# Will this change to a Trainium2 kernel pass its check?

The kernel runs 3 model parts in a row (nomic, lumina, bloom560) on the 8 cores of one Trainium2 chip. It is written with Tile and Bass and kept as a source tree under src/, which a build step joins into one file. The check builds it, runs it in the instruction-level simulator with the race detector on, and compares the outputs with a reference. The source before the change passes.

## The change

~~~diff
--- a/src/bloom560/cache.py
+++ b/src/bloom560/cache.py
@@ -39,4 +39,7 @@
         for h in range(HEADS):
             pe.transpose(env, t[h * 64 : (h + 1) * 64, c, :], env.stream.take("b.k")[:, b, h, c, :])
     pe.copy(env, "act" if b % 2 else "dve", keys(env, b), t[:])
+def spare(env):
+    k, v = (env.stream.take(n)[:].rearrange("p b h c e -> p (b h c e)") for n in ("b.k", "b.v"))
+    return [x.rearrange("p (o c) -> p o c", o=8) for x in (k[:, 0:4096], k[:, 4096:8192], v[:, 0:4096])]
 
--- a/src/bloom560/chain.py
+++ b/src/bloom560/chain.py
@@ -1,6 +1,6 @@
 from src.bloom560 import attend, ffn, norm, qkv, tokens
 from src.bloom560.config import B_A, B_M, G_A, G_M
-def steps(env, first):
+def steps(env, block):
     state = {}
     def center(x, x_bf):
         state["c"] = norm.center(env, x, x_bf)
@@ -10,9 +10,8 @@
         state["x_bf"] = ffn.project(env)
     x = lambda: env.sb("b.x")[:]
     return [
-        lambda: tokens.gate_up(env, first("gate"), first("up")),
-        lambda: tokens.partial(env, first("down")),
-        None,
+        lambda: tokens.gate_up(env, block("gate"), block("up")),
+        lambda: tokens.partial(env, block("down")),
         None,
         None,
         lambda: (tokens.finish(env), center(x(), x())),
@@ -23,7 +22,6 @@
         None,
         lambda: attend.flip(env),
         lambda: attend.values(env),
-        None,
         None,
         None,
         project,
--- a/src/bloom560/plan.py
+++ b/src/bloom560/plan.py
@@ -9,8 +9,8 @@
 def buffers():
     wide = [P, KC, B]
     return [
-        Buffer("b.k", [P, B, HEADS, C, 64], BF, L_ATT, L_FFN),
-        Buffer("b.v", [P, B, HEADS, C, 64], BF, L_ATT, L_FFN),
+        Buffer("b.k", [P, B, HEADS, C, 64], BF, L_ATT, L_OUT),
+        Buffer("b.v", [P, B, HEADS, C, 64], BF, L_ATT, L_OUT),
         Buffer("b.rows", [VECS, P], BF, L_ATT, L_FFN),
         Buffer("b.vec", [P, VECS], F32, L_ATT, L_OUT),
         Buffer("b.slope", [ROWS, 1], BF, L_ATT, L_FFN),
@@ -57,5 +57,5 @@
     wo = [Load(f"b.wo{i}", [P, 4, KC * P], BF, [(lambda t: t[:], rows_of(ins["bloom560_w_o"])[:, 4 * i : 4 * i + 4])]) for i in range(2)]
     up = Load("b.up", [P, KC, HIDDEN], BF, [(lambda t: t[:], rows_of(ins["bloom560_w_up"]))])
     down = Load("b.down", [P, HIDDEN // P, KC * P], BF, [(lambda t: t[:], rows_of(ins["bloom560_w_down"]))])
-    return [(3, wqkv), (6, wo[0]), (6, wo[1]), (7, up), (7, down)]
+    return [(2, wqkv), (3, wo[0]), (3, wo[1]), (4, up), (4, down)]
 
--- a/src/bloom560/tokens.py
+++ b/src/bloom560/tokens.py
@@ -9,7 +9,7 @@
     t = env.ps(plan.XT, [P, KC, B], F32, "b.xt")
     for k in range(KC):
         nc.tensor.transpose(t[:, k, :], x1[0:B, k * P : (k + 1) * P], ident[0:B, 0:B])
-    pe.copy(env, "act", msg[:].rearrange("p (k b) -> p k b", b=B), env.sb("l.hT")[:, :, 0:B])
+    pe.copy(env, "act", msg[:].rearrange("p (k b) -> p k b", b=B), env.sb("l.hT")[:, 0, :, 0:B])
     pe.copy(env, "act", env.sb("b.x1own")[:].rearrange("p (k b) -> p k b", b=B), t[:])
     p = "R p c -> S p R c"
     env.exchange.gather((env.sb("b.msgs")[:], msg[:], p), (env.sb("b.x1s")[:], env.sb("b.x1own")[:], p), stream="bloom")
--- a/src/common/exchange.py
+++ b/src/common/exchange.py
@@ -1,18 +1,53 @@
-from src.common.types import EVERYONE
+from concourse import mybir
+from concourse.libnrt import PhysicalAddress, get_dma_mask_from_physical, logical_to_physical_core_id
+from concourse.replica_groups import get_hbm_peer
+from src.common.types import CORES, EVERYONE
+POOL = [mybir.EngineType.Pool]
+ARMS = 256
+def core_of(arm, rank):
+    logical = arm.logical - arm.logical % CORES + rank
+    to = PhysicalAddress.from_phys(logical_to_physical_core_id(logical, arm.node_id_4, trn_type="TRN2"))
+    return to, get_dma_mask_from_physical(arm.pa.phys, to.phys)
 class Exchange:
     def __init__(self, env):
-        self.env, self.tc = env, env.tc
+        self.env, self.tc, self.serial = env, env.tc, 0
+    def _quiet(self, tile, quiet):
+        if quiet:
+            self.env.stream.hold_next(tile)
+    def _open(self, outs, stream):
+        return self.tc.collective(replica_groups=EVERYONE, shared_outs=outs, sems=1, stream=stream)
     def _send(self, moves, how, stream=None, quiet=False):
-        if quiet:
-            self.env.stream.hold_next(moves[0][0])
-        with self.tc.collective(replica_groups=EVERYONE, shared_outs=[d for d, _, _ in moves], sems=1, stream=stream) as cc:
-            (sem,) = cc.sems
+        outs = [d for d, _, _ in moves]
+        self._quiet(outs[0], quiet)
+        with self._open(outs, stream) as cc:
             total = 0
             for dst, src, pattern in moves:
-                total += cc.remote_dma_broadcast_einops(dst, src, remote_sem=sem, **{how: pattern})
-            cc.wait_inc(sem, total, acquire=[d for d, _, _ in moves])
+                total += cc.remote_dma_broadcast_einops(dst, src, remote_sem=cc.sems[0], **{how: pattern})
+            cc.wait_inc(cc.sems[0], total, acquire=outs)
     def gather(self, *moves, **how):
         self._send(moves, "repeat", **how)
     def scatter(self, *moves, **how):
         self._send(moves, "rearrange", **how)
+    def _alone(self):
+        self.serial += 1
+        return f"alone{self.serial}"
+    def swap(self, dst, src, quiet=False):
+        self._quiet(dst, quiet)
+        with self._open([dst], self._alone()) as cc:
+            for arm in self.tc.SwitchCoreId(POOL, n=ARMS // 2):
+                peer = get_hbm_peer(arm.pa)
+                cc.remote_dma(
+                    dst, src, remote_sem=cc.sems[0], pid=peer.peer_pid, routing_id=peer.peer_routing_id, dma_engine_mask=peer.peer_dma_mask
+                )
+            cc.wait_inc(cc.sems[0], 16, acquire=[dst])
+    def to_first(self, slots, src):
+        whole = [s for s in slots]
+        with self._open(whole, self._alone()) as cc:
+            for arm in self.tc.SwitchCoreId(POOL, n=ARMS):
+                rank = arm.logical % CORES
+                first, mask = core_of(arm, 0)
+                cc.remote_dma(slots[rank], src, remote_sem=cc.sems[0], pid=first.pnc, routing_id=first.rid, dma_engine_mask=mask)
+                if rank == 0:
+                    masks = [get_dma_mask_from_physical(core_of(arm, r)[0].phys, first.phys) for r in range(CORES)]
+                    cc.wait_inc(cc.sems[0], sum(m.bit_count() for m in masks), acquire=whole)
 
--- a/src/lumina/config.py
+++ b/src/lumina/config.py
@@ -2,6 +2,6 @@
 HEADS = 3
 NT, NR = 8, 8
 KC, KZ = 12, 6
-BLOCK = 512
+BLOCK, BLOCKS = 512, 4
 MODS = 6
 
--- a/src/lumina/ffn.py
+++ b/src/lumina/ffn.py
@@ -1,46 +1,57 @@
 from src.common import glu, pe
-from src.common.types import BF, F32, P
+from src.common.types import ALU, BF, F32, P
 from src.lumina import plan
-from src.lumina.config import BLOCK, HIDDEN, KC
-N = HIDDEN // BLOCK
-def product(env, b, name, role):
+from src.lumina.config import BLOCKS, D, KC
+OWN, OTHER = 0, 1
+def product(env, b, half, rows, name, role):
     w, hT = env.stream.take(f"l.{name}{b}"), env.sb("l.hT")
-    t = env.ps(role, [P, BLOCK], F32, f"l.{name}")
-    pe.accumulate(env, t[:], [(hT[:, k, :], w[:, k, :]) for k in range(KC)])
+    t = env.ps(role, [P, 2, rows.stop - rows.start, P], F32, f"l.{name}")
+    for j in range(2):
+        at = (2 * half + j) * P
+        pe.accumulate(env, t[:, j], [(w[:, k, at : at + P], hT[:, rows, k, :]) for k in range(KC)])
     return t
-def flip(env, b, hid):
-    t = env.ps(plan.HIDT, [P, 4, P], BF, "l.hidt")
-    for j in range(4):
-        pe.transpose(env, t[:, j, :], hid[:, j * P : (j + 1) * P])
-    hidT = env.arena.next("l.hidT")
-    pe.copy(env, "dve", hidT[:], t[:])
-    return hidT
-def down(env, b, hidT, y):
-    w = env.stream.take(f"l.down{b}")
-    order = [(k, j) for k in range(4) for j in range(3)] if b < N - 1 else [(k, j) for j in range(3) for k in range(4)]
+def hidden(env, b, half, rows, hidT, beside):
+    gate = product(env, b, half, rows, "gate", plan.GATE)
+    beside()
+    up = product(env, b, half, rows, "up", plan.UP)
+    n = rows.stop - rows.start
+    th, tmp = (env.arena.next(x)[:, :, 0:n] for x in ("l.th", "l.tmp"))
+    glu.gated(env, hidT[:, 2 * half : 2 * half + 2, rows], gate[:], up[:], th, tmp)
+    beside()
+def down(env, b, hidT, whose):
+    w, y, acc = env.stream.take(f"l.down{b}"), env.ps(plan.DOWN, [P, 3, 512], F32, "l.down"), env.arena.one("l.acc", whose)
+    order = [(k, j) for k in range(4) for j in range(3)] if b < BLOCKS - 1 else [(k, j) for j in range(3) for k in range(4)]
     for k, j in order:
-        kk = 4 * b + k
-        env.nc.tensor.matmul(y[:, j, :], lhsT=hidT[:, k, :], rhs=w[:, k, j * 512 : (j + 1) * 512], start=kk == 0, stop=kk == 4 * N - 1)
-def run(env, beside):
-    y = env.ps(plan.DOWN, [P, 3, 512], F32, "l.down")
-    for b in range(N + 1):
-        if b < N:
-            gate = product(env, b, "gate", plan.GATE)
+        env.nc.tensor.matmul(y[:, j, :], lhsT=hidT[:, k, whose, :], rhs=w[:, k, j * 512 : (j + 1) * 512], start=k == 0, stop=k == 3)
+    flat = y[:].rearrange("p a b -> p (a b)")
+    if b == 0:
+        pe.copy(env, "act", acc[:], flat)
+    elif b < BLOCKS - 1:
+        env.nc.vector.tensor_tensor(out=acc[:], in0=acc[:], in1=flat, op=ALU.add)
+    elif whose == OTHER:
+        env.nc.vector.tensor_tensor(out=env.sb("l.give")[:], in0=acc[:], in1=flat, op=ALU.add)
+        env.exchange.swap(env.sb("l.got")[:], env.sb("l.give")[:])
+    return y
+def run(env, beside, prepare):
+    last, both = BLOCKS - 1, slice(0, 2)
+    older = None
+    for b in range(BLOCKS):
+        hidT = env.arena.next("l.hidT")
+        for half in range(2):
+            hidden(env, b, half, both if b < last else slice(OTHER, OTHER + 1), hidT, beside)
             if b:
-                env.stream.done(f"l.gate{b}")
-            beside()
-            up = product(env, b, "up", plan.UP)
-            if b:
-                env.stream.done(f"l.up{b}")
-            hid = env.arena.next("l.hid")
-            glu.gated(env, hid[:], gate[:], up[:], env.arena.next("l.th")[:], env.arena.next("l.tmp")[:])
-            beside()
-        if b:
-            down(env, b - 1, hidT, y)
-            if b > 1:
-                env.stream.done(f"l.down{b - 1}")
-            beside()
-        if b < N:
-            hidT = flip(env, b, hid)
-    return y
+                down(env, b - 1, older, (OTHER, OWN)[half])
+                beside()
+        if 0 < b < last:
+            env.stream.done(f"l.gate{b}")
+            env.stream.done(f"l.up{b}")
+        if b > 1:
+            env.stream.done(f"l.down{b - 1}")
+        older = hidT
+    down(env, last, older, OTHER)
+    beside()
+    for half in range(2):
+        hidden(env, last, half, slice(OWN, OWN + 1), older, beside)
+    prepare()
+    return down(env, last, older, OWN)
 
--- a/src/lumina/finish.py
+++ b/src/lumina/finish.py
@@ -1,14 +1,19 @@
-from src.common.types import ALU, BF, P
+from src.common.types import ALU, CORES
 from src.lumina.config import D
 W = D // 3
-def finish(env, ff):
-    v, y, x1, mod5 = env.nc.vector, env.sb("l.y"), env.sb("l.x1"), env.stream.take("l.mod5")
+def prepare(env):
+    v, acc, mod5 = env.nc.vector, env.arena.one("l.acc", 0), env.stream.take("l.mod5")
+    v.tensor_tensor(out=acc[:], in0=acc[:], in1=env.sb("l.got")[:], op=ALU.add)
+    v.tensor_tensor(out=acc[:], in0=acc[:], in1=mod5[:], op=ALU.mult)
+    v.tensor_tensor(out=acc[:], in0=acc[:], in1=env.sb("l.x1")[:], op=ALU.add)
+def finish(env, ff, spare):
+    v, y, acc, mod5 = env.nc.vector, env.sb("l.y"), env.arena.one("l.acc", 0), env.stream.take("l.mod5")
     for j in range(3):
         cols, t = slice(j * W, (j + 1) * W), env.arena.next("l.lnf")
         v.tensor_tensor(out=t[:], in0=ff[:, j, :], in1=mod5[:, cols], op=ALU.mult)
-        v.tensor_tensor(out=y[:, cols], in0=t[:], in1=x1[:, cols], op=ALU.add)
-        a = env.stream.take(f"l.all{j}")
-        env.exchange.gather((a[:], y[:, cols], "R p c -> S p R c"))
+        v.tensor_tensor(out=y[:, cols], in0=t[:], in1=acc[:, cols], op=ALU.add)
+        a = spare[j]
+        env.exchange.to_first([a[:, r, :] for r in range(CORES)], y[:, cols])
         for h in range(2):
             out = env.outs[1][512 * h : 512 * (h + 1), cols].rearrange("(o j) c -> j o c", j=64)
             env.nc.sync.dma_start(out=out, in_=a[64 * h : 64 * h + 64])
--- a/src/lumina/mix.py
+++ b/src/lumina/mix.py
@@ -39,5 +39,6 @@
         for k in range(KC // 2):
             at = (i * KC // 2 + k) * P
             pe.transpose(env, ps[:, k, :], h[:, at : at + P])
-        pe.copy(env, "act" if i else "dve", env.sb("l.hT")[:, i * KC // 2 : (i + 1) * KC // 2, :], ps[:])
+        pe.copy(env, "act" if i else "dve", env.sb("l.hT")[:, 0, i * KC // 2 : (i + 1) * KC // 2, :], ps[:])
+    env.exchange.swap(env.sb("l.hT")[:, 1], env.sb("l.hT")[:, 0])
 
--- a/src/lumina/plan.py
+++ b/src/lumina/plan.py
@@ -4,13 +4,13 @@
 from src.common.stages import L_ATT, L_FFN, L_MIX, L_OUT, L_QKV, N_FFN, N_LOAD, N_MIX, N_OUT
 from src.common.stream import Load
 from src.common.types import BF, F32, P
-from src.lumina.config import BLOCK, D, HEADS, HIDDEN, KC, KZ, MODS, NR, NT
+from src.lumina.config import BLOCK, BLOCKS, D, HEADS, HIDDEN, KC, KZ, MODS, NR, NT
 COND, MOD, BIAS, WIDE, WARM = (7, 1, 1), (0, 1, 1), (4, 2, 1), (6, 1, 1), (5, 1, 1)
 QKV, TR0 = (0, 2, 2), (6, 1, 2)
 ATT = {"s0": ((0, 1, 3), (3, 1, 3)), "s": ((0, 1, 1), (1, 1, 1)), "st": (2, 2, 2), "pv": (6, 2, 1), "tr": (0, 1, 1), "tr0": TR0}
 MIXT = (6, 1, 2)
 PROJ, ROWT = (0, 3, 1), (3, 1, 2)
-GATE, UP, HIDT, DOWN = (0, 1, 1), (1, 1, 1), (2, 1, 1), (3, 3, 1)
+GATE, UP, DOWN = (0, 1, 1), (1, 1, 1), (2, 3, 1)
 def buffers(last):
     w = 3 * HEADS * 64
     return attention.buffers("l.", NT, NR, HEADS, L_QKV, L_ATT) + [
@@ -42,11 +42,13 @@
         Buffer("l.h", [P, D], BF, L_MIX, L_MIX),
         Buffer("l.ln", [P, D], F32, L_MIX, L_MIX),
         Buffer("l.lnf", [P, D // 3], F32, L_OUT, L_OUT, copies=2),
-        Buffer("l.hT", [P, KC, P], BF, L_MIX, L_FFN),
-        Buffer("l.hid", [P, BLOCK], BF, L_FFN, L_FFN, copies=2),
-        Buffer("l.hidT", [P, BLOCK // P, P], BF, L_FFN, L_FFN, copies=2),
-        Buffer("l.th", [P, BLOCK], BF, L_FFN, L_FFN, copies=2),
-        Buffer("l.tmp", [P, BLOCK], F32, L_FFN, L_FFN, copies=2),
+        Buffer("l.hT", [P, 2, KC, P], BF, L_ATT, L_FFN),
+        Buffer("l.hidT", [P, BLOCK // P, 2, P], BF, L_FFN, L_FFN, copies=2),
+        Buffer("l.th", [P, 2, 2, P], BF, L_FFN, L_FFN, copies=2),
+        Buffer("l.tmp", [P, 2, 2, P], F32, L_FFN, L_FFN, copies=2),
+        Buffer("l.acc", [P, D], F32, L_FFN, L_OUT, copies=2),
+        Buffer("l.give", [P, D], BF, L_FFN, L_OUT),
+        Buffer("l.got", [P, D], BF, L_ATT, L_OUT),
         Buffer("l.y", [P, D], BF, L_OUT, last),
     ]
 def chunks(w, row, n):
@@ -59,7 +61,7 @@
         parts.append((lambda t, i=i: t[:, :, i * 192 : (i + 1) * 192], chunks(ins["lumina_w_" + n], 0, KC)))
     return out + [Load("l.wqkv", [P, KC, 3 * HEADS * 64], BF, parts)]
 def block_loads(env, i):
-    at = ((env.pid + i) % (HIDDEN // BLOCK)) * BLOCK
+    at = (env.pid % 2) * (HIDDEN // 2) + ((env.pid // 2 + i) % BLOCKS) * BLOCK
     out = []
     for n in ("gate", "up"):
         src = env.ins["lumina_w_" + n][:, bass.ds(at, BLOCK)].rearrange("(k p) c -> p k c", p=P)
@@ -76,16 +78,14 @@
     flat = mods[:, :].rearrange("(m c) p -> m (c p)", m=MODS)
     wide = [(lambda t, m=m: t[:, m - 2, :], flat[m, :].partition_broadcast(P)) for m in range(2, 5)]
     wide = [Load("l.wide", [P, 3, D], BF, wide, buffer="l.wide"), Load("l.mod5", [P, D], BF, [(lambda t: t[:], flat[5, :].partition_broadcast(P))], buffer="l.mod5")]
-    blocks = [block_loads(env, i) for i in range(HIDDEN // BLOCK)]
+    blocks = [block_loads(env, i) for i in range(BLOCKS)]
     use = blocks[0][0:2] + blocks[1][0:2] + blocks[0][2:]
     for i in range(2, len(blocks)):
         use += blocks[i][0:2] + blocks[i - 1][2:]
     use += blocks[-1][2:]
     use[4:4] = cache + wide
     for i, ld in beside:
-        at = use.index(blocks[i][1])
+        at = use.index(blocks[i][0]) if i < BLOCKS else use.index(blocks[-1][2])
         use[at:at] = [ld]
     return mods, out + use
-def last_loads():
-    return [Load(f"l.all{j}", [P, 8, D // 3], BF, []) for j in range(3)]
 
--- a/src/nomic/ffn.py
+++ b/src/nomic/ffn.py
@@ -20,7 +20,8 @@
     return y
 def up_extra(env, q):
     hT, hid = env.sb("n.hxT"), env.sb("n.hidx")
-    ps = [env.ps(role, [P, 2 * N, EXTRA], F32, tag) for role, tag in ((plan.X_GATE, "n.xgate"), (plan.X_UP, "n.xup"))]
+    roles = plan.X_LATE if q else plan.X_EARLY
+    ps = [env.ps(role, [P, 2 * N, EXTRA], F32, tag) for role, tag in zip(roles, ("n.xgate", "n.xup"))]
     for b in (2 * q, 2 * q + 1):
         w = env.stream.take(f"n.gu{b}")
         for i in range(2):
--- a/src/nomic/plan.py
+++ b/src/nomic/plan.py
@@ -10,7 +10,7 @@
 PROJ_MAIN, PROJ_EXTRA, ROWT, SHARE = (0, 2, 1), (7, 1, 1), (2, 1, 1), (6, 1, 1)
 GATE, UP, DOWN_MAIN = (0, 1, 2), (2, 1, 2), (4, 2, 1)
 ZT = (6, 1, 1)
-X_GATE, X_UP, X_DOWN = (0, 1, 2), (2, 1, 2), (4, 1, 1)
+X_EARLY, X_LATE, X_DOWN = ((6, 1, 1), (7, 1, 1)), ((0, 1, 2), (2, 1, 2)), (4, 1, 1)
 WO_PAD = 1536
 def buffers():
     seg = [segments.HEIGHT, D // segments.PARTS]
@@ -37,7 +37,7 @@
         Buffer("n.hT", [P, KC, MAIN], BF, N_MIX, N_FFN),
         Buffer("n.hxT", [P, KC, EXTRA], BF, N_FFN, L_QKV),
         Buffer("n.hid", [P, HIDDEN // P, MAIN], BF, N_FFN, N_FFN),
-        Buffer("n.hidx", [P, HIDDEN // P, EXTRA], BF, N_OUT, L_QKV),
+        Buffer("n.hidx", [P, HIDDEN // P, EXTRA], BF, N_FFN, L_QKV),
         Buffer("n.th", [P, 3, MAIN], BF, N_FFN, L_QKV, copies=2),
         Buffer("n.tmp", [P, 3, MAIN], F32, N_FFN, L_QKV, copies=2),
         Buffer("n.ym", [P, D], BF, N_OUT, L_MIX),
--- a/src/schedule.py
+++ b/src/schedule.py
@@ -28,7 +28,7 @@
 from src.nomic.config import HEADS, NR, NT
 LIMIT = 206 * 1024
 BY_HAND = {mybir.EngineType.PE, mybir.EngineType.DVE, mybir.EngineType.Activation}
-RING = 112 * 1024
+RING = 96 * 1024
 def run(env):
     with ExitStack() as stack:
         buffers = consts.buffers(LAST) + small.buffers(LAST) + segments.buffers(LAST) + attention.shared(HEADS, nconfig.ROWS, lconfig.ROWS, L_ATT) + [Buffer("ring", [P, RING // 2], BF, 0, LAST)]
@@ -47,7 +47,7 @@
         fold.tables_start(env)
         make_identity(env.nc, env.sb("l.identf")[:])
         env.mods, rest = lplan.loads(env, bplan.cache_loads(ins), bplan.loads(ins))
-        loads = lplan.early_loads(ins) + nplan.loads(ins) + rest + lplan.last_loads()
+        loads = lplan.early_loads(ins) + nplan.loads(ins) + rest
         env.stream = Stream(env, loads, "ring")
         env.stream.pump()
         with env.tc.manual_schedule(engines=BY_HAND):
@@ -71,7 +71,7 @@
         beside_nomic(env, b)
     rows.main_norm(env, nffn.down(env), env.sb("n.hm")[:], env.sb("n.ym")[:], 2)
     nfinish.hand_over(env, lconfig.EPS, env.sb("l.z"))
-    for q in range(4):
+    for q in range(1, 4):
         nffn.up_extra(env, q)
     y = nffn.down_extra(env)
     pe.warm(env, nplan.WARM, 14, "n.warm")
@@ -86,6 +86,7 @@
         nmix.flip_extra(env)
     if b == 4:
         modulate.widen(env, env.mods)
+        nffn.up_extra(env, 0)
 def lumina(env):
     att = attention.Attention(env, "l.", lconfig.NT, lconfig.NR, lconfig.HEADS, lplan.ATT, env.sb("l.mix"), 4)
     lqkv.run(env, att)
@@ -102,8 +103,8 @@
     tokens.send(env)
     feed_forward(env)
 def feed_forward(env):
-    steps = [None, None] + chain.steps(env, lambda n: env.stream.take(f"l.{n}0"))
-    last_use = {3: ("l.gate0", "l.up0"), 5: ("l.down0",)}
+    steps = [None] * 3 + chain.steps(env, lambda n: env.stream.take(f"l.{n}0"))
+    last_use = {4: ("l.gate0", "l.up0"), 10: ("l.down0",)}
     made = 0
     def beside():
         nonlocal made
@@ -114,7 +115,8 @@
             made += 1
             for n in last_use.get(made, ()):
                 env.stream.done(n)
-    lfinish.finish(env, lffn.run(env, beside))
+    y = lffn.run(env, beside, lambda: lfinish.prepare(env))
+    lfinish.finish(env, y, cache.spare(env))
     while made < len(steps):
         beside()
 
~~~

## Review

The diff moves buffer lifetimes in src/bloom560/plan.py (b.k, b.v to L_OUT) and the load positions in its last line. This look, taken from those hunks, asks which buffers of that file exist, with which shapes and lifetimes, and how the loads b.wo, b.up and b.down are placed.

~~~text
$ cat -n src/bloom560/plan.py | sed -n '1,61p'
1	from src.bloom560.config import B, C, HEADS, HIDDEN, KC, PAST, ROWS, VECS
2	from src.common.arena import Buffer
3	from src.common.stages import L_ATT, L_FFN, L_MIX, L_OUT
4	from src.common.stream import Load
5	from src.common.types import BF, F32, P
6	VEC, KFLIP = (6, 1, 1), (6, 1, 2)
7	XT, GATE, UP, DOWN, SUM, QKV = (7, 1, 1), (6, 1, 1), (7, 1, 1), (6, 1, 1), (6, 1, 1), (7, 1, 1)
8	SCORE, NEW, PT, PV, WIDE, OUT, YT = (6, 1, 1), (7, 1, 1), (7, 1, 1), (6, 1, 1), (7, 1, 1), (7, 1, 1), (7, 1, 1)
9	def buffers():
10	    wide = [P, KC, B]
11	    return [
12	        Buffer("b.k", [P, B, HEADS, C, 64], BF, L_ATT, L_FFN),
13	        Buffer("b.v", [P, B, HEADS, C, 64], BF, L_ATT, L_FFN),
14	        Buffer("b.rows", [VECS, P], BF, L_ATT, L_FFN),
15	        Buffer("b.vec", [P, VECS], F32, L_ATT, L_OUT),
16	        Buffer("b.slope", [ROWS, 1], BF, L_ATT, L_FFN),
17	        Buffer("b.alibi", [ROWS, PAST], F32, L_ATT, L_FFN),
18	        Buffer("b.sel", [ROWS, P], BF, L_ATT, L_FFN),
19	        Buffer("b.stack", [ROWS, B], BF, L_ATT, L_FFN),
20	        Buffer("b.qz", [P, B, ROWS], BF, L_ATT, L_FFN),
21	        Buffer("b.pz", [P, ROWS], BF, L_ATT, L_FFN),
22	        Buffer("b.msg", [P, 192], BF, L_MIX, L_FFN),
23	        Buffer("b.msgs", [P, 8, 192], BF, L_MIX, L_FFN),
24	        Buffer("b.x1own", [P, KC * B], F32, L_MIX, L_FFN),
25	        Buffer("b.x1s", [P, 8, KC * B], F32, L_MIX, L_FFN),
26	        Buffer("b.lhid", [P, 4, B], BF, L_FFN, L_FFN),
27	        Buffer("b.x", wide, BF, L_FFN, L_OUT),
28	        Buffer("b.f32", wide, F32, L_FFN, L_OUT, copies=6),
29	        Buffer("b.x1", wide, F32, L_FFN, L_OUT),
30	        Buffer("b.sq", wide, BF, L_FFN, L_OUT, copies=3),
31	        Buffer("b.h", wide, BF, L_FFN, L_OUT),
32	        Buffer("b.qkv", [P, 3, B], F32, L_FFN, L_FFN),
33	        Buffer("b.s", [ROWS, PAST + 1], F32, L_FFN, L_FFN, copies=2),
34	        Buffer("b.p", [ROWS, PAST + 1], BF, L_FFN, L_FFN),
35	        Buffer("b.pT", [P, C, ROWS], BF, L_FFN, L_FFN),
36	        Buffer("b.d", [ROWS, B], BF, L_FFN, L_FFN),
37	        Buffer("b.mix", [P, B], BF, L_FFN, L_FFN),
38	        Buffer("b.mixall", [P, 8, B], BF, L_FFN, L_FFN),
39	        Buffer("b.hid", [P, HIDDEN // P, B], BF, L_FFN, L_OUT),
40	        Buffer("b.part", wide, F32, L_FFN, L_OUT),
41	        Buffer("b.parts", [P, 8, KC * B], F32, L_FFN, L_OUT),
42	        Buffer("b.y", wide, BF, L_OUT, L_OUT),
43	        Buffer("b.out", [B, KC, P], BF, L_OUT, L_OUT),
44	    ]
45	def rows_of(w):
46	    return w.rearrange("(k p) c -> p k c", p=P)
47	def cache_loads(ins):
48	    out = []
49	    for n in "kv":
50	        src = ins[f"bloom560_{n}_past"].rearrange("b h (p c) e -> p b h (c e)", c=C)
51	        parts = [(lambda t, h=h: t[:, :, h].rearrange("p b c e -> p b (c e)"), src[:, :, h]) for h in range(HEADS)]
52	        out.append(Load(f"b.{n}", [P, B, HEADS, C, 64], BF, parts, buffer=f"b.{n}"))
53	    return out
54	def loads(ins):
55	    parts = [(lambda t, i=i: t[:, :, i * P : (i + 1) * P], rows_of(ins[f"bloom560_w_{n}"])) for i, n in enumerate("qkv")]
56	    wqkv = Load("b.wqkv", [P, KC, 3 * P], BF, parts)
57	    wo = [Load(f"b.wo{i}", [P, 4, KC * P], BF, [(lambda t: t[:], rows_of(ins["bloom560_w_o"])[:, 4 * i : 4 * i + 4])]) for i in range(2)]
58	    up = Load("b.up", [P, KC, HIDDEN], BF, [(lambda t: t[:], rows_of(ins["bloom560_w_up"]))])
59	    down = Load("b.down", [P, HIDDEN // P, KC * P], BF, [(lambda t: t[:], rows_of(ins["bloom560_w_down"]))])
60	    return [(3, wqkv), (6, wo[0]), (6, wo[1]), (7, up), (7, down)]
~~~

The lines showed that b.s, b.p, b.pT, b.mixall end in L_FFN, b.hid to b.out end in L_OUT, and b.parts begins in L_FFN. Since the diff drops None entries in chain.steps and grows the count of beside() calls, this look asks what each step does and how many there are.

~~~text
$ cat -n src/bloom560/chain.py | sed -n '1,40p'
1	from src.bloom560 import attend, ffn, norm, qkv, tokens
2	from src.bloom560.config import B_A, B_M, G_A, G_M
3	def steps(env, first):
4	    state = {}
5	    def center(x, x_bf):
6	        state["c"] = norm.center(env, x, x_bf)
7	    def scale(gain, bias):
8	        norm.scale(env, env.sb("b.h")[:], *state["c"], gain, bias)
9	    def project():
10	        state["x_bf"] = ffn.project(env)
11	    x = lambda: env.sb("b.x")[:]
12	    return [
13	        lambda: tokens.gate_up(env, first("gate"), first("up")),
14	        lambda: tokens.partial(env, first("down")),
15	        None,
16	        None,
17	        None,
18	        lambda: (tokens.finish(env), center(x(), x())),
19	        lambda: scale(G_A, B_A),
20	        None,
21	        lambda: qkv.run(env),
22	        lambda: attend.weights(env),
23	        None,
24	        lambda: attend.flip(env),
25	        lambda: attend.values(env),
26	        None,
27	        None,
28	        None,
29	        project,
30	        lambda: center(env.sb("b.x1")[:], state["x_bf"]),
31	        lambda: scale(G_M, B_M),
32	        None,
33	        lambda: ffn.up(env),
34	        lambda: ffn.down(env),
35	        None,
36	        None,
37	        lambda: ffn.finish(env),
38	    ]
~~~

The diff changes buffer lifetimes measured in stages; this look asks how src/common/arena.py, imported by the plan read above, gives addresses and whether two buffers with overlapping uses may share bytes.

~~~text
$ cat -n src/common/arena.py | sed -n '1,60p'
1	import random
2	from bisect import insort
3	from src.common.types import BANK, size_of
4	ALIGN = 64
5	class Buffer:
6	    def __init__(self, name, shape, dtype, first, last, copies=1):
7	        self.name, self.shape, self.dtype, self.first, self.last, self.copies = name, list(shape), dtype, first, last, copies
8	        self.size = -(-size_of(shape, dtype) // ALIGN) * ALIGN
9	        self.offset = None
10	    @property
11	    def total(self):
12	        return self.size * self.copies
13	    def overlaps(self, other):
14	        return self.first <= other.last and other.first <= self.last
15	def first_fit(order):
16	    placed, top = [], 0
17	    for b in order:
18	        at = 0
19	        for start, p in placed:
20	            if p.overlaps(b):
21	                if at + b.total <= start:
22	                    break
23	                at = max(at, start + p.total)
24	        insort(placed, (at, b), key=lambda x: x[0])
25	        top = max(top, at + b.total)
26	    return top, placed
27	def pack(buffers, limit, tries=300):
28	    rng, best = random.Random(1), None
29	    for i in range(tries):
30	        order = sorted(buffers, key=lambda b: -b.total * (rng.uniform(0.3, 1) if i else 1))
31	        best = min(best or (1 << 30, None), first_fit(order), key=lambda x: x[0])
32	        if best[0] <= limit:
33	            break
34	    assert best[0] <= limit, f"SBUF plan needs {best[0]} bytes of {limit}"
35	    for at, b in best[1]:
36	        b.offset = at
37	    return best[0]
38	class Arena:
39	    def __init__(self, stack, tc, buffers, limit):
40	        self.used = pack(buffers, limit)
41	        self.plan = {b.name: b for b in buffers}
42	        assert len(self.plan) == len(buffers), "two buffers have one name"
43	        self.sbuf = stack.enter_context(tc.sbuf_pool(name="arena", bufs=1))
44	        self.psum = stack.enter_context(tc.psum_pool(name="banks", bufs=1))
45	        self.turn, self.kept, self.serial = {}, {}, 0
46	    def fresh(self, name, copy=0, shape=None, dtype=None):
47	        b = self.plan[name]
48	        self.serial += 1
49	        return self.sbuf.tile(shape or b.shape, dtype or b.dtype, name=f"{name.replace('.', '_')}_{self.serial}", offset=b.offset + copy * b.size)
50	    def one(self, name, copy=0):
51	        if (name, copy) not in self.kept:
52	            self.kept[name, copy] = self.fresh(name, copy)
53	        return self.kept[name, copy]
54	    def next(self, name):
55	        i = self.turn.get(name, 0)
56	        self.turn[name] = (i + 1) % self.plan[name].copies
57	        return self.fresh(name, i)
58	    def bytes_at(self, name, offset, shape, dtype):
59	        b = self.plan[name]
60	        assert offset + size_of(shape, dtype) <= b.total, (name, offset, shape)
~~~

The steps list holds the attention, b.wo projection, up and down in fixed order, 25 entries before the change; arena.py first_fit may share bytes between buffers whose stage ranges do not meet, so a use outside its range may fall on another buffer's live bytes. From the hunks on src/schedule.py, this look asks how beside() consumes steps and last_use.

~~~text
$ cat -n src/schedule.py | sed -n '28,107p'
28	from src.nomic.config import HEADS, NR, NT
29	LIMIT = 206 * 1024
30	BY_HAND = {mybir.EngineType.PE, mybir.EngineType.DVE, mybir.EngineType.Activation}
31	RING = 112 * 1024
32	def run(env):
33	    with ExitStack() as stack:
34	        buffers = consts.buffers(LAST) + small.buffers(LAST) + segments.buffers(LAST) + attention.shared(HEADS, nconfig.ROWS, lconfig.ROWS, L_ATT) + [Buffer("ring", [P, RING // 2], BF, 0, LAST)]
35	        buffers += nplan.buffers() + lplan.buffers(LAST) + bplan.buffers()
36	        env.arena = Arena(stack, env.tc, buffers, LIMIT)
37	        env.pid = env.nc.partition_id()
38	        env.consts = Consts(env)
39	        attention.clear(env)
40	        env.exchange = Exchange(env)
41	        ins = env.ins
42	        att = attention.Attention(env, "n.", NT, NR, HEADS, nplan.ATT, env.sb("n.mix"), NT)
43	        nload.start(env)
44	        segments.start(env)
45	        modulate.start(env)
46	        nload.start_rows(env)
47	        fold.tables_start(env)
48	        make_identity(env.nc, env.sb("l.identf")[:])
49	        env.mods, rest = lplan.loads(env, bplan.cache_loads(ins), bplan.loads(ins))
50	        loads = lplan.early_loads(ins) + nplan.loads(ins) + rest + lplan.last_loads()
51	        env.stream = Stream(env, loads, "ring")
52	        env.stream.pump()
53	        with env.tc.manual_schedule(engines=BY_HAND):
54	            nomic(env, att)
55	            lumina(env)
56	def nomic(env, att):
57	    pe.warm(env, nplan.WARM, 12, "n.warm")
58	    nqkv.run(env, att)
59	    modulate.condition(env)
60	    att.run()
61	    nmix.send(env)
62	    modulate.own_part(env)
63	    fold.tables(env)
64	    fold.prepare(env)
65	    for c in range(lconfig.KZ):
66	        fold.weights(env, c)
67	    pe.warm(env, nplan.WARM, 12, "n.warm")
68	    nmix.project(env, lambda: beside_norm(env))
69	    for b in range(nffn.BLOCKS):
70	        nffn.up(env, b)
71	        beside_nomic(env, b)
72	    rows.main_norm(env, nffn.down(env), env.sb("n.hm")[:], env.sb("n.ym")[:], 2)
73	    nfinish.hand_over(env, lconfig.EPS, env.sb("l.z"))
74	    for q in range(4):
75	        nffn.up_extra(env, q)
76	    y = nffn.down_extra(env)
77	    pe.warm(env, nplan.WARM, 14, "n.warm")
78	    rows.extra_norm(env, y[:], env.sb("n.hx")[:], env.sb("n.yx")[:], 2)
79	def beside_norm(env):
80	    fold.bias(env)
81	    pe.warm(env, nplan.WARM, 6, "n.warm")
82	def beside_nomic(env, b):
83	    if b == 0:
84	        nmix.project_extra(env)
85	    if b == 2:
86	        nmix.flip_extra(env)
87	    if b == 4:
88	        modulate.widen(env, env.mods)
89	def lumina(env):
90	    att = attention.Attention(env, "l.", lconfig.NT, lconfig.NR, lconfig.HEADS, lplan.ATT, env.sb("l.mix"), 4)
91	    lqkv.run(env, att)
92	    env.stream.allow("b.k", "b.v")
93	    cache.start(env)
94	    nfinish.store(env)
95	    att.run()
96	    env.stream.allow("l.wide", "l.mod5")
97	    lmix.send(env)
98	    cache.tables(env)
99	    for b in range(16):
100	        cache.flip_keys(env, b)
101	    lmix.project(env, lambda: pe.warm(env, lplan.WARM, 26, "l.warm"))
102	    tokens.send(env)
103	    feed_forward(env)
104	def feed_forward(env):
105	    steps = [None, None] + chain.steps(env, lambda n: env.stream.take(f"l.{n}0"))
106	    last_use = {3: ("l.gate0", "l.up0"), 5: ("l.down0",)}
107	    made = 0
~~~

The lines showed steps with two leading None entries and last_use; the remaining feed_forward body was cut at line 107. From RING, allow and take in those lines and done in the diff, this look asks where src/common/stream.py implements the stream's methods.

~~~text
$ grep -rnE 'stream\.(take|done|allow|hold_next|pump)|def |hold_next|while made|made' src/common/stream.py
4:    def __init__(self, name, shape, dtype, parts, buffer=None, pad=0):
7:def place_in_ring(loads, size):
22:    def __init__(self, env, loads, ring):
28:    def pump(self):
38:    def _issue(self, ld, t, sem):
45:    def allow(self, *names):
48:    def hold_next(self, tile):
51:    def take(self, name):
54:    def done(self, name):
~~~

The grep pointed to src/common/stream.py lines 4 to 54. This look, following those definitions, asks how ring offsets are assigned and what a missing done does when RING shrinks to 96 KiB.

~~~text
$ cat -n src/common/stream.py | sed -n '1,62p'
1	from src.common.types import size_of
2	LANES = 10
3	class Load:
4	    def __init__(self, name, shape, dtype, parts, buffer=None, pad=0):
5	        self.name, self.shape, self.dtype, self.parts, self.buffer = name, list(shape), dtype, parts, buffer
6	        self.size = -(-size_of(shape, dtype) // 64) * 64 + pad
7	def place_in_ring(loads, size):
8	    at, laps, spans = 0, [], []
9	    for ld in loads:
10	        if ld.buffer:
11	            spans.append((0, 0))
12	            laps.append((0, []))
13	            continue
14	        if at + ld.size > size:
15	            at = 0
16	        over = [i for i, (a, b) in enumerate(spans) if a < at + ld.size and at < b]
17	        spans.append((at, at + ld.size))
18	        laps.append((at, over))
19	        at += ld.size
20	    return laps
21	class Stream:
22	    def __init__(self, env, loads, ring):
23	        self.env, self.loads, self.ring = env, loads, ring
24	        self.place = place_in_ring(loads, env.arena.plan[ring].total)
25	        self.index = {ld.name: i for i, ld in enumerate(loads)}
26	        self.tiles, self.finished, self.holds, self.allowed, self.issued = {}, set(), {}, set(), 0
27	        self.sems = [env.tc.alloc_semaphore(f"stream{i}") for i in range(LANES)]
28	    def pump(self):
29	        while self.issued < len(self.loads):
30	            ld, (at, over) = self.loads[self.issued], self.place[self.issued]
31	            if (ld.buffer and ld.name not in self.allowed) or any(i not in self.finished for i in over):
32	                return
33	            t = self.env.sb(ld.buffer) if ld.buffer else self.env.arena.bytes_at(self.ring, at, ld.shape, ld.dtype)
34	            if ld.parts:
35	                self._issue(ld, t, self.sems[self.issued % LANES])
36	            self.tiles[ld.name] = t
37	            self.issued += 1
38	    def _issue(self, ld, t, sem):
39	        sp = self.env.nc.sync
40	        with self.env.tc.tile_critical(name=f"stream_{ld.name}".replace(".", "_"), done={(sem, 16 * len(ld.parts)): [t]}):
41	            if ld.name in self.holds:
42	                sp.keepalive_nop([sp.lower_ap(self.holds[ld.name])])
43	            for dst, src in ld.parts:
44	                sp.dma_start(out=dst(t), in_=src).then_inc(sem, 16)
45	    def allow(self, *names):
46	        self.allowed |= set(names)
47	        self.pump()
48	    def hold_next(self, tile):
49	        if self.issued < len(self.loads):
50	            self.holds[self.loads[self.issued].name] = tile
51	    def take(self, name):
52	        assert name in self.tiles, f"{name} is not under way: the ring is at {self.loads[self.issued].name}"
53	        return self.tiles[name]
54	    def done(self, name):
55	        self.finished.add(self.index[name])
56	        self.tiles.pop(name)
57	        self.pump()
~~~

stream.py showed that loads are issued in list order, a ring load once every earlier load overlapping its span is finished and a load with its own buffer once allowed; take fails an assert on a load not yet issued. Offsets start again at 0 when a load does not fit in the ring, 98304 bytes after the change. This look, from the hunks on src/lumina/plan.py, asks the sizes and order of the loads there and which buffers they meet.

~~~text
$ cat -n src/lumina/plan.py | sed -n '14,91p'
14	def buffers(last):
15	    w = 3 * HEADS * 64
16	    return attention.buffers("l.", NT, NR, HEADS, L_QKV, L_ATT) + [
17	        Buffer("l.cond", [P, 64], BF, N_LOAD, N_MIX),
18	        Buffer("l.rows", [KC, 2, P], BF, N_LOAD, N_MIX),
19	        Buffer("l.mod", [P, 9], F32, N_LOAD, N_MIX),
20	        Buffer("l.modall", [P, 8, 9], F32, N_LOAD, L_FFN),
21	        Buffer("l.identf", [P, P], F32, N_LOAD, L_MIX),
22	        Buffer("l.mod0", [P, KC], BF, N_MIX, L_QKV),
23	        Buffer("l.modrows", [MODS * KC, P], BF, N_FFN, N_FFN),
24	        Buffer("l.modf", [P, MODS * KC], F32, N_MIX, N_FFN),
25	        Buffer("l.wide", [P, 3, D], BF, L_MIX, L_MIX),
26	        Buffer("l.mod5", [P, D], BF, L_MIX, L_OUT),
27	        Buffer("l.wf", [P, KZ, w], BF, N_MIX, L_QKV),
28	        Buffer("l.brow", [1, w], BF, N_MIX, L_QKV),
29	        Buffer("l.fold", [P, w], BF, N_MIX, N_FFN, copies=2),
30	        Buffer("l.angles", [P, 2, NR, 32], BF, N_LOAD, N_FFN),
31	        Buffer("l.gains", [P, 2, 64], BF, N_LOAD, N_FFN),
32	        Buffer("l.cc", [P, NR, 2, 64], BF, N_MIX, L_QKV),
33	        Buffer("l.ss", [P, NR, 2, 64], BF, N_MIX, L_QKV),
34	        Buffer("l.z", [P, 8, KZ, P], BF, N_OUT, L_QKV),
35	        Buffer("l.raw", [P, 2, 2, HEADS, 64], BF, L_QKV, L_QKV, copies=2),
36	        Buffer("l.sq", [P, 2, 2, HEADS, 64], BF, L_QKV, L_QKV, copies=2),
37	        Buffer("l.rope", [P, 4, HEADS, 64], BF, L_QKV, L_QKV, copies=2),
38	        Buffer("l.mix", [P, NT, HEADS * 64], BF, L_ATT, L_MIX),
39	        Buffer("l.send", [P, 8, 2, P], BF, L_ATT, L_MIX),
40	        Buffer("l.recv", [P, 2, 8, P], BF, L_ATT, L_MIX),
41	        Buffer("l.x1", [P, D], F32, L_MIX, L_OUT),
42	        Buffer("l.h", [P, D], BF, L_MIX, L_MIX),
43	        Buffer("l.ln", [P, D], F32, L_MIX, L_MIX),
44	        Buffer("l.lnf", [P, D // 3], F32, L_OUT, L_OUT, copies=2),
45	        Buffer("l.hT", [P, KC, P], BF, L_MIX, L_FFN),
46	        Buffer("l.hid", [P, BLOCK], BF, L_FFN, L_FFN, copies=2),
47	        Buffer("l.hidT", [P, BLOCK // P, P], BF, L_FFN, L_FFN, copies=2),
48	        Buffer("l.th", [P, BLOCK], BF, L_FFN, L_FFN, copies=2),
49	        Buffer("l.tmp", [P, BLOCK], F32, L_FFN, L_FFN, copies=2),
50	        Buffer("l.y", [P, D], BF, L_OUT, last),
51	    ]
52	def chunks(w, row, n):
53	    return w[row : row + n * P, :].rearrange("(k p) c -> p k c", p=P)
54	def early_loads(ins):
55	    mod = ins["lumina_w_mod"]
56	    out = [Load(f"l.wmod{i}", [P, 2, 9 * P], BF, [(lambda t: t[:], chunks(mod, 2 * i * P, 2))]) for i in range(KC // 2)]
57	    parts = []
58	    for i, n in enumerate(("k", "q", "v")):
59	        parts.append((lambda t, i=i: t[:, :, i * 192 : (i + 1) * 192], chunks(ins["lumina_w_" + n], 0, KC)))
60	    return out + [Load("l.wqkv", [P, KC, 3 * HEADS * 64], BF, parts)]
61	def block_loads(env, i):
62	    at = ((env.pid + i) % (HIDDEN // BLOCK)) * BLOCK
63	    out = []
64	    for n in ("gate", "up"):
65	        src = env.ins["lumina_w_" + n][:, bass.ds(at, BLOCK)].rearrange("(k p) c -> p k c", p=P)
66	        out.append(Load(f"l.{n}{i}", [P, KC, BLOCK], BF, [(lambda t: t[:], src)]))
67	    src = env.ins["lumina_w_down"][bass.ds(at, BLOCK), :].rearrange("(k p) c -> p k c", p=P)
68	    return out + [Load(f"l.down{i}", [P, 4, D], BF, [(lambda t: t[:], src)])]
69	def loads(env, cache, beside):
70	    wo = env.ins["lumina_w_o"].rearrange("(r q) c -> q r c", q=HEADS * 64)
71	    out = []
72	    for i in range(4):
73	        two = slice(2 * i, 2 * i + 2)
74	        out.append(Load(f"l.wo{i}", [P, 2, 2, D], BF, [(lambda t: t[:, 0], wo[0:P, two]), (lambda t: t[0:64, 1], wo[P:, two])]))
75	    mods = env.nc.dram_tensor("l_mods", [MODS * KC, P], BF)
76	    flat = mods[:, :].rearrange("(m c) p -> m (c p)", m=MODS)
77	    wide = [(lambda t, m=m: t[:, m - 2, :], flat[m, :].partition_broadcast(P)) for m in range(2, 5)]
78	    wide = [Load("l.wide", [P, 3, D], BF, wide, buffer="l.wide"), Load("l.mod5", [P, D], BF, [(lambda t: t[:], flat[5, :].partition_broadcast(P))], buffer="l.mod5")]
79	    blocks = [block_loads(env, i) for i in range(HIDDEN // BLOCK)]
80	    use = blocks[0][0:2] + blocks[1][0:2] + blocks[0][2:]
81	    for i in range(2, len(blocks)):
82	        use += blocks[i][0:2] + blocks[i - 1][2:]
83	    use += blocks[-1][2:]
84	    use[4:4] = cache + wide
85	    for i, ld in beside:
86	        at = use.index(blocks[i][1])
87	        use[at:at] = [ld]
88	    return mods, out + use
89	def last_loads():
90	    return [Load(f"l.all{j}", [P, 8, D // 3], BF, []) for j in range(3)]
~~~

lumina/plan.py showed blocks of 12288 bytes each for gate, up and down, and l.hT ending in L_FFN. After the change, 27 beside() calls precede the last down, against 26 entries, so the final bloom step may run before l.hT and l.hidT are finished. Open: b.y and b.out placement, ring, swap counts, PSUM banks 6 and 7. This look asks what ffn.finish allocates and when.

~~~text
$ cat -n src/bloom560/ffn.py | sed -n '1,60p'
1	from src.bloom560 import plan
2	from src.bloom560.config import B, B_DOWN, B_O, B_UP, HIDDEN, KC
3	from src.bloom560.norm import per_feature
4	from src.common import pe
5	from src.common.types import ACT, ALU, AX, BF, F32, P
6	CUBE, ROOT = 0.044715, 0.7978845608028654
7	def project(env):
8	    nc, m, x1 = env.nc, env.sb("b.mixall"), env.sb("b.x1")
9	    base, xb = env.arena.next("b.f32"), env.arena.next("b.sq")
10	    nc.vector.tensor_tensor(out=base[:], in0=env.sb("b.x")[:], in1=per_feature(env, B_O), op=ALU.add)
11	    w = [env.stream.take(f"b.wo{i}") for i in range(2)]
12	    ps = env.ps(plan.OUT, [P, KC, B], F32, "b.o")
13	    for j in range(KC):
14	        pe.accumulate(env, ps[:, j, :], [(w[r // 4][:, r % 4, j * P : (j + 1) * P], m[:, r, :]) for r in range(8)])
15	    for i in range(2):
16	        env.stream.done(f"b.wo{i}")
17	    nc.vector.tensor_tensor(out=x1[:], in0=ps[:], in1=base[:], op=ALU.add)
18	    nc.vector.tensor_copy(xb[:], x1[:])
19	    return xb
20	def up(env):
21	    nc, h, hid, n = env.nc, env.sb("b.h"), env.sb("b.hid"), HIDDEN // P
22	    w = env.stream.take("b.up")
23	    ps = env.ps(plan.UP, [P, n, B], F32, "b.upp")
24	    for j in range(n):
25	        pe.accumulate(env, ps[:, j, :], [(w[:, k, j * P : (j + 1) * P], h[:, k, :]) for k in range(KC)])
26	    env.stream.done("b.up")
27	    x, t = (env.arena.next("b.f32")[:, 0:n, :] for _ in range(2))
28	    nc.vector.tensor_tensor(out=x, in0=ps[:], in1=per_feature(env, B_UP, n), op=ALU.add)
29	    nc.vector.tensor_tensor(out=t, in0=x, in1=x, op=ALU.mult)
30	    nc.vector.tensor_scalar(out=t, in0=t, scalar1=CUBE, scalar2=1.0, op0=ALU.mult, op1=ALU.add)
31	    nc.vector.tensor_tensor(out=t, in0=t, in1=x, op=ALU.mult)
32	    nc.scalar.activation(out=t, in_=t, func=ACT.Tanh, scale=ROOT)
33	    nc.vector.scalar_tensor_tensor(out=t, in0=t, scalar=1.0, in1=x, op0=ALU.add, op1=ALU.mult)
34	    nc.vector.tensor_scalar(out=hid[:], in0=t, scalar1=0.5, scalar2=None, op0=ALU.mult)
35	def down(env):
36	    hid, part, n = env.sb("b.hid"), env.sb("b.part"), HIDDEN // P
37	    w = env.stream.take("b.down")
38	    ps = env.ps(plan.DOWN, [P, KC, B], F32, "b.downp")
39	    for j in range(KC):
40	        pe.accumulate(env, ps[:, j, :], [(w[:, k, j * P : (j + 1) * P], hid[:, k, :]) for k in range(n)])
41	    env.stream.done("b.down")
42	    pe.copy(env, "act", part[:], ps[:])
43	    env.exchange.gather((env.sb("b.parts")[:], part[:].rearrange("p k b -> p (k b)"), "R p c -> S p R c"), stream="bloom")
44	def finish(env):
45	    nc, y, out = env.nc, env.sb("b.y"), env.sb("b.out")
46	    base, total = (env.arena.next("b.f32") for _ in range(2))
47	    nc.vector.tensor_tensor(out=base[:], in0=env.sb("b.x1")[:], in1=per_feature(env, B_DOWN), op=ALU.add)
48	    nc.vector.reduce_sum(out=total[:].rearrange("p k b -> p (k b)"), in_=env.sb("b.parts")[:].rearrange("p r c -> p c r"), axis=AX.X)
49	    nc.vector.tensor_tensor(out=y[:], in0=total[:], in1=base[:], op=ALU.add)
50	    t = env.ps(plan.YT, [B, KC, P], BF, "b.yt")
51	    for k in range(KC):
52	        pe.transpose(env, t[:, k, :], y[:, k, :])
53	    pe.copy(env, "act", out[:], t[:])
54	    nc.gpsimd.dma_start(out=env.outs[2][:, :], in_=out[:].rearrange("b k p -> b (k p)"))
~~~

ffn.finish writes b.y, b.out, both L_OUT, and now likely runs at beside() call 26, before the last down. After the change the ring order is lplan.early_loads, nplan.loads, then the rest from lplan.loads; sizes of the nomic loads are missing. From nffn.up_extra and X_EARLY in the diff, this look asks which nomic loads are released where and what uses PSUM banks 6 and 7.

~~~text
$ grep -rnE 'Load\(|stream\.done|env\.ps\(|^[A-Z_, 0-9]+ = |^def |return \[|return load' src/nomic
src/nomic/mix.py:5:def send(env):
src/nomic/mix.py:11:        t = env.ps(plan.MIXT, [n, NT, P], BF, "n.mixt")
src/nomic/mix.py:18:def pairs(recv, wo, cols):
src/nomic/mix.py:20:    return [(of(a, k, g), wo[0:k, a * GROUPS + g, cols]) for g in range(GROUPS) for a, k in ((0, P), (1, 64))]
src/nomic/mix.py:21:def project(env, beside):
src/nomic/mix.py:23:    y = env.ps(plan.PROJ_MAIN, [MAIN, 2, 512], F32, "n.pm")
src/nomic/mix.py:28:    t = env.ps(plan.ROWT, [P, KC, MAIN], BF, "n.rowt")
src/nomic/mix.py:32:def project_extra(env):
src/nomic/mix.py:34:    y = env.ps(plan.PROJ_EXTRA, [segments.HEIGHT, 256], F32, "n.px")
src/nomic/mix.py:36:    env.stream.done("n.wo")
src/nomic/mix.py:38:def flip_extra(env):
src/nomic/mix.py:40:    t = env.ps(plan.SHARE, [P, 2, segments.HEIGHT], BF, "n.rowx")
src/nomic/config.py:1:ROWS, D, HIDDEN, EPS = 1280, 768, 3072, 1e-5
src/nomic/config.py:2:HEADS, GROUPS = 3, 4
src/nomic/config.py:3:MAIN, EXTRA = 128, 32
src/nomic/config.py:4:NT, NR = 5, 10
src/nomic/config.py:5:KC = D // 128
src/nomic/config.py:6:BLOCK = 384
src/nomic/config.py:7:FIRST = 256
src/nomic/rows.py:6:H = segments.HEIGHT
src/nomic/rows.py:7:def main_norm(env, y, x, out, i):
src/nomic/rows.py:14:def extra_norm(env, y, x, out, i):
src/nomic/rows.py:18:    segments.share_moments(env, env.ps(plan.SHARE, [H, 2], F32, "n.share")[:], t[:, 24:26], t[:, 28:29])
src/nomic/plan.py:7:QKV, XT, TR0, WARM = (0, 2, 2), (4, 1, 2), (6, 1, 2), (7, 1, 1)
src/nomic/plan.py:8:ATT = {"s0": ((0, 1, 2), (2, 2, 2)), "s": ((0, 1, 1), (1, 2, 1)), "st": (3, 2, 2), "pv": (7, 1, 1), "tr": (0, 1, 1), "tr0": TR0}
src/nomic/plan.py:9:MIXT = (5, 1, 2)
src/nomic/plan.py:10:PROJ_MAIN, PROJ_EXTRA, ROWT, SHARE = (0, 2, 1), (7, 1, 1), (2, 1, 1), (6, 1, 1)
src/nomic/plan.py:11:GATE, UP, DOWN_MAIN = (0, 1, 2), (2, 1, 2), (4, 2, 1)
src/nomic/plan.py:12:ZT = (6, 1, 1)
src/nomic/plan.py:13:X_GATE, X_UP, X_DOWN = (0, 1, 2), (2, 1, 2), (4, 1, 1)
src/nomic/plan.py:14:WO_PAD = 1536
src/nomic/plan.py:15:def buffers():
src/nomic/plan.py:48:def chunks(w, row, n):
src/nomic/plan.py:50:def loads(ins):
src/nomic/plan.py:52:    out = [Load("n.wo", [P, 2 * GROUPS, D], BF, [(lambda t: t[:, 0:GROUPS, :], wo[0:P]), (lambda t: t[0:64, GROUPS:, :], wo[P:])], pad=WO_PAD)]
src/nomic/plan.py:57:        out.append(Load(f"n.gu{b}", [P, 2, KC, BLOCK], BF, parts))
src/nomic/plan.py:59:        out.append(Load(f"n.down{b}", [P, 4, D], BF, [(lambda t: t[:], chunks(ins["nomic_w_down"], b * 512, 4))]))
src/nomic/finish.py:6:W = D // segments.PARTS
src/nomic/finish.py:7:def hand_over(env, eps, dest):
src/nomic/finish.py:12:    ps = env.ps(plan.ZT, [P, KC, P], BF, "n.ztp")
(61 lines in all)
~~~

The list ended before src/nomic/ffn.py, so where gu blocks are released is not shown; it shows bank roles 6 and 7 in PROJ_EXTRA, SHARE and ZT. arena.fresh gives tiles a fixed offset and bloom's finish may allocate over live L_FFN bytes. This look asks what the Tile library does with a tile whose fixed offset overlaps a live one.

~~~text
$ grep -rnE 'overlap|implicit.*release|released (tile|by)|use.after|stale|already released|evict' docs
(library or docs, not printed)
~~~

The grep pointed to docs/trainium-docs/programming-models/02-tile.md line 48: tiles placed by hand may overlap, and Tile adds waits at a tile's first write on tiles written earlier there. Following it, this look asks whether a later use of the older tile is then refused, cyclic or reads new bytes.

~~~text
$ cat -n docs/trainium-docs/programming-models/02-tile.md | sed -n '44,72p'
(library or docs, not printed)
~~~

02-tile.md line 48 showed that a tile's first write waits for the last use of tiles written earlier on its bytes; lines 62 to 63 name a compile deadlock; those lines did not show what shared_outs guarantees, which stays open. From src/schedule.py line 107, where the earlier output ended, this look asks whether beside() runs exactly one entry each time.

~~~text
$ cat -n src/schedule.py | sed -n '104,122p'
104	def feed_forward(env):
105	    steps = [None, None] + chain.steps(env, lambda n: env.stream.take(f"l.{n}0"))
106	    last_use = {3: ("l.gate0", "l.up0"), 5: ("l.down0",)}
107	    made = 0
108	    def beside():
109	        nonlocal made
110	        if made < len(steps):
111	            step = steps[made]
112	            if step:
113	                step()
114	            made += 1
115	            for n in last_use.get(made, ()):
116	                env.stream.done(n)
117	    lfinish.finish(env, lffn.run(env, beside))
118	    while made < len(steps):
119	        beside()
~~~

The lines confirmed one entry per beside() call. The changed list has 3 + 23 = 26 entries; the calls number 4 + 6 + 6 + 6 + 1 + 4 = 27, so bloom ffn.finish runs in call 26. Packed offsets and collective handshakes were not read and stay open. Does the build find a wait cycle there?

## Verdict

1. The change shortens the bloom chain to 3 + 23 = 26 entries, while lffn.run now calls beside() 27 times (4 + 3*6 + 1 + 4). schedule.py:108-116 runs one entry per call, so ffn.finish runs in call 26, inside the last own half.
2. Before, 27 entries met 2 + 7*3 + 1 = 24 calls; ffn.finish ran after lfinish, when the L_FFN tiles had had their last use.
3. b.y and b.out are declared L_OUT only (plan.py:42-43). arena.py:13-25 lets them share bytes with L_FFN-only buffers. After call 26 the up product still reads l.hT, gated writes l.hidT, and the last down reads it.
4. 02-tile.md:48: a tile's first write waits for the last use of tiles written earlier on its bytes. If b.y or b.out lies on the live l.hidT copy, DVE or Activation waits for the last down on PE, which itself needs the later gated work in the hand-made order: a cycle. The packed offsets were not computed, so the overlap is likely, not shown.
5. Block 0 weights: gate0 and up0 are released after entry 4, down0 after entry 10, both after their last use in call order.
6. Open: ring offsets at 96 KiB, with src/nomic/ffn.py unread; the wait counts of swap and to_first; the handshake on b.k and b.v; banks 6 and 7 for up_extra(0). None outweighs step 4.

Forecast: deadlock.

## The check

~~~text
tile_stack_nomic_lumina_bloom560.py: 43 modules, 1556 lines
E   concourse.bass_interp.DeadlockException: Deadlock detected!
E   Tile b_out_633_5188 (needed by I-5203, InstActivation from src/common/pe.py:11) is waiting for a slot of tag 'offset=156672 bytes=2048 bufs=1 align_bytes=32' of pool 'arena' (bufs=1); live tiles on the bytes of that tag's free slots: l_hidT_599_4628.
E   If tiles on the same bytes must be live at the same time, give one of them other bytes, for example with offset= or a larger ring window.
Core 0 deadlocked waiting for tile slot b_out_633_5188 (space=SB, bytes=262144, tag=Some("offset=156672 bytes=2048 bufs=1 align_bytes=32_arena_95")) in I-5203
(cores stuck: [0]; every core's waits and its program are in check.log)
1 failed
~~~

## Finding the cause

The build named b_out (Activation) waiting on live l_hidT_599 at offset 156672, so the overlap that was left open is real. The cure may be a lifetime from L_FFN, which needs 2304 more bytes there. From the buffers lists in src/schedule.py lines 34 to 35, this look asks which further buffers are live in L_FFN.

~~~text
$ grep -rnE 'Buffer\(.*(last|LAST|L_FFN|L_OUT|until|end)|^(ROWS|P|BANK|B|VECS|PAST|C|KC|HEADS|B, ).* = ' src/common
src/common/small.py:5:    return [Buffer("c.small", [P, WIDTH], F32, 0, last, copies=12)]
src/common/consts.py:5:    return [Buffer("c.ident", [P, P], BF, 0, last), Buffer("c.ones", [P, P], BF, 0, last), Buffer("c.wide", [P, 512], BF, 0, last)]
src/common/attention.py:10:    return [Buffer(f"att.{n}", [P, heads, w], BF, 0, last) for n, w in (("kT", keys), ("qT", queries), ("qA", queries))]
src/common/attention.py:16:        Buffer(pre + "kv", [P, nr, 2 * heads, A], BF, first, last),
src/common/attention.py:17:        Buffer(pre + "qn", [P, nt, heads, A], BF, first, last),
src/common/attention.py:18:        Buffer(pre + "PT", [P, nt * P], BF, last, last, copies=4),
src/common/exchange.py:5:POOL = [mybir.EngineType.Pool]
src/common/types.py:2:P = 128
src/common/types.py:3:CORES = 8
src/common/types.py:4:BF = mybir.dt.bfloat16
src/common/types.py:9:BANK = 2048
src/common/segments.py:3:ROWS, PARTS = 32, 3
src/common/segments.py:6:    return [Buffer("c.share", [HEIGHT, HEIGHT], F32, 0, last)]
~~~

The previous look lists shared buffers. Independently, the bloom shapes in src/bloom560/plan.py depend on ROWS, VECS, PAST, C and B; this look asks their values in src/bloom560/config.py so that bytes live in L_FFN can be summed.

~~~text
$ grep -rnE = src/bloom560/config.py
1:B, D, PAST, HEADS, HIDDEN, EPS = 16, 1024, 512, 2, 512, 1e-5
2:KC = D // 128
3:C = PAST // 128
4:ROWS = B * HEADS
5:G_A, B_A, B_O, G_M, B_M, B_DOWN, B_Q, B_K, B_V, B_UP, VECS = 0, 8, 16, 24, 32, 40, 48, 49, 50, 51, 55
~~~

Also from the buffers list in src/schedule.py: this look asks which nomic and segment buffers of src/nomic reach into L_FFN or later and so count in the same sum.

~~~text
$ grep -rnE 'Buffer\(' src/nomic
src/nomic/plan.py:18:        Buffer("n.xin", [P, NR, D], BF, N_LOAD, N_QKV),
src/nomic/plan.py:19:        Buffer("n.xT", [P, KC, ROWS], BF, N_LOAD, N_QKV),
src/nomic/plan.py:20:        Buffer("n.xmain", [P, D], BF, N_LOAD, N_MIX),
src/nomic/plan.py:21:        Buffer("n.xextra", seg, BF, N_LOAD, N_FFN),
src/nomic/plan.py:22:        Buffer("n.cc", [P, NR, 64], BF, N_LOAD, N_QKV),
src/nomic/plan.py:23:        Buffer("n.ss", [P, NR, 64], BF, N_LOAD, N_QKV),
src/nomic/plan.py:24:        Buffer("n.rope", [P, HEADS, 64], BF, N_QKV, N_QKV, copies=4),
src/nomic/plan.py:25:        Buffer("n.wqkv", [P, KC, 3 * HEADS * 64], BF, N_LOAD, N_QKV),
src/nomic/plan.py:26:        Buffer("n.mix", [P, NT, HEADS * 64], BF, N_ATT, N_MIX),
src/nomic/plan.py:27:        Buffer("n.sendm", [P, 8, 2, 64], BF, N_ATT, N_MIX),
src/nomic/plan.py:28:        Buffer("n.sendx", [P, 8, 2, 16], BF, N_ATT, N_MIX),
src/nomic/plan.py:29:        Buffer("n.recvm", [P, 2, 8, 64], BF, N_LOAD, N_MIX),
src/nomic/plan.py:30:        Buffer("n.recvx", [P, 2, 8, 16], BF, N_LOAD, N_FFN),
src/nomic/plan.py:31:        Buffer("n.vec", [P, 4, D], BF, N_LOAD, N_OUT),
src/nomic/plan.py:32:        Buffer("n.vecx", [seg[0], 4, seg[1]], BF, N_LOAD, L_QKV),
src/nomic/plan.py:33:        Buffer("n.hm", [P, D], BF, N_MIX, N_OUT),
src/nomic/plan.py:34:        Buffer("n.hx", seg, BF, N_FFN, L_QKV),
src/nomic/plan.py:35:        Buffer("n.ln", [P, D], F32, N_MIX, N_OUT),
src/nomic/plan.py:36:        Buffer("n.lnx", seg, F32, N_FFN, L_QKV),
src/nomic/plan.py:37:        Buffer("n.hT", [P, KC, MAIN], BF, N_MIX, N_FFN),
src/nomic/plan.py:38:        Buffer("n.hxT", [P, KC, EXTRA], BF, N_FFN, L_QKV),
src/nomic/plan.py:39:        Buffer("n.hid", [P, HIDDEN // P, MAIN], BF, N_FFN, N_FFN),
src/nomic/plan.py:40:        Buffer("n.hidx", [P, HIDDEN // P, EXTRA], BF, N_FFN, L_QKV),
src/nomic/plan.py:41:        Buffer("n.th", [P, 3, MAIN], BF, N_FFN, L_QKV, copies=2),
src/nomic/plan.py:42:        Buffer("n.tmp", [P, 3, MAIN], F32, N_FFN, L_QKV, copies=2),
src/nomic/plan.py:43:        Buffer("n.ym", [P, D], BF, N_OUT, L_MIX),
src/nomic/plan.py:44:        Buffer("n.yx", seg, BF, L_QKV, L_QKV),
src/nomic/plan.py:45:        Buffer("n.z", [P, D], BF, N_OUT, N_OUT),
src/nomic/plan.py:46:        Buffer("n.zT", [P, KC, P], BF, N_OUT, N_OUT),
~~~

src/common and src/nomic listed the shared and nomic buffers; those ending by L_ATT, L_QKV or L_MIX do not count in L_FFN. src/bloom560/config.py gives B 16 and KC 8, so b.y and b.out take 256 and 2048 bytes. This run asks whether a plan with both from L_FFN packs under LIMIT and passes.

The message names b_out_633, written by Activation in pe.copy, waiting for bytes of l_hidT_599, still live. The shortened chain in src/bloom560/chain.py makes 26 entries with the three leading None, and the new lffn.run calls beside() 27 times, so ffn.finish runs in call 26, within the last own half of L_FFN. src/bloom560/plan.py still gives b.out and b.y the range L_OUT only, so first_fit in src/common/arena.py may place b.out on l.hidT, whose range ends in L_FFN. After call 26 the gated product still writes that l.hidT tile and the last down reads it. The Activation copy into b.out stands ahead of the later Activation and PE work that would end l.hidT, a cycle. Before the change 24 calls met 27 entries, and ffn.finish ran after lfinish.

~~~diff
--- a/src/bloom560/plan.py
+++ b/src/bloom560/plan.py
@@ -39,8 +39,8 @@
         Buffer("b.hid", [P, HIDDEN // P, B], BF, L_FFN, L_OUT),
         Buffer("b.part", wide, F32, L_FFN, L_OUT),
         Buffer("b.parts", [P, 8, KC * B], F32, L_FFN, L_OUT),
-        Buffer("b.y", wide, BF, L_OUT, L_OUT),
-        Buffer("b.out", [B, KC, P], BF, L_OUT, L_OUT),
+        Buffer("b.y", wide, BF, L_FFN, L_OUT),
+        Buffer("b.out", [B, KC, P], BF, L_FFN, L_OUT),
     ]
 def rows_of(w):
     return w.rearrange("(k p) c -> p k c", p=P)
~~~

The packer should likely find a plan below 206 KiB with 2304 more bytes in L_FFN; b.y and b.out then share no byte with l.hT or l.hidT, the cycle goes, and the check likely passes. The main risk is the packing limit; the collective counts remain unread.

~~~text
tile_stack_nomic_lumina_bloom560.py: 43 modules, 1556 lines
Relative error of output 0 in the simulator: 3.608e-03
Relative error of output 1 in the simulator: 4.293e-03
Relative error of output 2 in the simulator: 5.831e-03
1 passed
~~~

## Why

The build failed: b_out_633, needed by an Activation copy (src/common/pe.py:11), waited for bytes on which l_hidT_599 was live. The changed lffn.run calls beside() 27 times against 26 entries, so ffn.finish runs in call 26, before the last gated write into l.hidT and the last down reading it. With PE, DVE and Activation ordered by hand, the copy stood ahead of the work that ends l.hidT. src/bloom560/plan.py gave b.out only L_OUT, so first_fit could put it on l.hidT, ending in L_FFN. Starting b.y and b.out in L_FFN passed; both moved together, so that run does not isolate b.out. In these runs, b.out on l.hidT's bytes failed when ffn.finish preceded l.hidT's last use.

Read before the verdict: src/bloom560/plan.py:1-61, src/bloom560/chain.py:1-40, src/common/arena.py:1-60, src/schedule.py:28-107, src/common/stream.py:1-62, src/lumina/plan.py:14-91, src/bloom560/ffn.py:1-60, docs/trainium-docs/programming-models/02-tile.md:44-72, src/schedule.py:104-122.
